# Will this change to a Trainium2 kernel pass its check?

The kernel runs 3 model parts in a row (tinyllama, hgrn, minicpm2) on the 8 cores of one Trainium2 chip. It is written with Tile and Bass and kept as a source tree under src/, which a build step joins into one file. The check builds it, runs it in the instruction-level simulator with the race detector on, and compares the outputs with a reference. The source before the change passes.

## The change

~~~diff
--- a/src/common/exchange.py
+++ b/src/common/exchange.py
@@ -68,12 +68,12 @@
         for arm in cx.tc.SwitchCoreId([mybir.EngineType.Pool], n=ARMS):
             rank = arm.logical % 8
             peer = _route(arm, rank, 0)
-            for (dst, slot, src), slots in zip(parts, arrived):
-                for to, what in zip(slot(rank), src):
-                    cc.remote_dma(to, what, remote_sem=slots, pid=peer.peer_pid, routing_id=peer.peer_routing_id, dma_engine_mask=peer.peer_dma_mask)
+            for (_, slot, src, senders), slots in zip(parts, arrived):
+                if rank < senders:
+                    cc.remote_dma(slot(rank), src, remote_sem=slots, pid=peer.peer_pid, routing_id=peer.peer_routing_id, dma_engine_mask=peer.peer_dma_mask)
             if rank == 0:
-                for (dst, slot, src), slots in zip(parts, arrived):
-                    engines = len(src) * sum(bin(_route(arm, r, 0).peer_dma_mask).count("1") for r in range(8))
+                for (dst, _, _, senders), slots in zip(parts, arrived):
+                    engines = sum(bin(_route(arm, r, 0).peer_dma_mask).count("1") for r in range(senders))
                     cc.wait_inc(slots, engines, acquire=[dst])
         self._sent(name)
 def _route(arm, sender, receiver):
--- a/src/minicpm2/finish.py
+++ b/src/minicpm2/finish.py
@@ -4,16 +4,9 @@
 def run(cx):
     nc, x = cx.nc, cx["x4_all"]
     recv, landing = cx["recv3"], cx["landing"]
-    groups = [slice(32 * i, 32 * i + SEQS) for i in range(4)]
-    last = (recv[:], lambda r: [recv[rows, r] for rows in groups], [cx["part3"][rows] for rows in groups])
-    before = (landing[:], lambda r: [landing[:, r]], [cx["y1_own"][:].rearrange("p g c -> p (g c)")])
-    cx.exchange.send_to_rank0("y2", [last, before])
+    before = cx["y1_own"][:].rearrange("p g c -> p (g c)")
+    cx.exchange.send_to_rank0("y2", [(recv[:], lambda r: recv[:, r], cx["part3"][:], 8), (landing[:], lambda r: landing[:, r], before, OWNERS)])
     yield
-    out = cx.outs[1].rearrange("(g p) (r c) -> g p r c", p=128, r=OWNERS)
-    for arm in cx.tc.SwitchCoreId([mybir.EngineType.SP], n=128):
-        if arm.logical % 8 == 0:
-            for g in range(3):
-                nc.sync.dma_start(out=out[g], in_=landing[:, :OWNERS, g * 256 : g * 256 + 256])
     ps = cx.bank([128, 384], F32, (1,))
     def add(r):
         nc.tensor.matmul(ps[:], lhsT=cx["ident"][:], rhs=recv[:, r, :], start=r == 0, stop=r == 7)
@@ -27,6 +20,11 @@
     y = cx.tile("y2", [128, 384], BF16)
     nc.vector.tensor_copy(y[:], ps[:])
     for i in range(4):
-        nc.sync.dma_start(out=cx.outs[2][:, i * 384 : i * 384 + 384], in_=y[32 * i : 32 * i + SEQS, :])
+        nc.scalar.dma_start(out=cx.outs[2][:, i * 384 : i * 384 + 384], in_=y[32 * i : 32 * i + SEQS, :])
+    out = cx.outs[1].rearrange("(g p) (r c) -> g p r c", p=128, r=OWNERS)
+    for arm in cx.tc.SwitchCoreId([mybir.EngineType.SP], n=128):
+        if arm.logical % 8 == 0:
+            for g in range(3):
+                nc.sync.dma_start(out=out[g], in_=landing[:, :OWNERS, g * 256 : g * 256 + 256])
     yield
 
--- a/src/minicpm2/mix.py
+++ b/src/minicpm2/mix.py
@@ -15,8 +15,7 @@
     nc.vector.tensor_copy(pT[:], ps[:])
     nc.scalar.copy(p_new[:SEQS], new[:])
     yield
-    out = cx.bank([128, 6, 64], F32, (6,))
-    nc.vector.memset(out[:], 0.0)
+    out = cx["mixed3"]
     for q in range(6):
         for k in range(BLOCKS + 1):
             for i in range(4):
--- a/src/minicpm2/mlp.py
+++ b/src/minicpm2/mlp.py
@@ -4,6 +4,8 @@
 from src.minicpm2.qkv import gained
 def up(cx):
     nc = cx.nc
+    out = cx.live["down3"] = cx.bank([128, 384], F32, (0,))
+    nc.vector.memset(out[:], 0.0)
     h, scale = gained(cx, cx["x4_all"], "minicpm2_g_m", "h4")
     gate, lift = (cx.bank([SEQS, HIDDEN], F32, (n,)) for n in (4, 5))
     for k in range(KT):
@@ -13,15 +15,14 @@
     side, hid = cx.tile("side3", [SEQS, HIDDEN], BF16), cx.tile("hid3", [SEQS, HIDDEN], BF16)
     nc.scalar.activation(out=side[:], in_=gate[:], func=ACT.Silu, scale=scale[:])
     nc.vector.scalar_tensor_tensor(out=hid[:], in0=lift[:], scalar=scale[:], in1=side[:], op0=ALU.mult, op1=ALU.mult)
+    yield
     ps = cx.bank([120, 4, SEQS], BF16, (6,))
     for k in range(4):
         transpose.to_bank(cx, ps[:, k, :], [(0, hid[:, k * 120 : k * 120 + 120])])
     nc.vector.tensor_copy(cx.tile("hidT3", [120, 4, SEQS], BF16)[:], ps[:])
     yield
 def down(cx):
-    nc, hid = cx.nc, cx["hidT3"]
-    ps = cx.bank([128, 384], F32, (0,))
-    nc.vector.memset(ps[:], 0.0)
+    nc, hid, ps = cx.nc, cx["hidT3"], cx["down3"]
     for i in range(4):
         for k in range(4):
             nc.tensor.matmul(ps[32 * i : 32 * i + SEQS, :], lhsT=hid[:, k, :], rhs=cx.stream.ktile("wd3", k)[:, i * 384 : i * 384 + 384], start=k == 0, stop=k == 3)
--- a/src/minicpm2/scores.py
+++ b/src/minicpm2/scores.py
@@ -3,6 +3,8 @@
 from src.minicpm2.config import PAIRS, ROWS
 def run(cx):
     nc, kT, qz = cx.nc, cx["kT3"], cx["qz"]
+    mixed = cx.live["mixed3"] = cx.bank([128, 6, 64], F32, (6,))
+    nc.vector.memset(mixed[:], 0.0)
     ps = cx.bank([ROWS, 1024], F32, (2,))
     for lo, hi in ((0, 512), (512, 641)):
         for j in range(PAIRS):
--- a/src/schedule.py
+++ b/src/schedule.py
@@ -124,20 +124,24 @@
     some(few, 1)
     some(turning, 2)
     go(few)
+    stored = finish1.store(cx, C, (0, 1))
+    some(turning, 6)
+    some(stored, 2)
+    go(finish2.reduce(cx, TAIL, TAIL, 6))
     some(scale, 1)
-    up, stored = mlp2.up(cx, B, (3, 4), scale), finish1.store(cx, C, (0, 1))
-    some(turning, 2)
-    some(stored, 2)
+    up = mlp2.up(cx, B, (3, 4), scale)
     some(up, 2)
-    go(finish2.reduce(cx, TAIL, TAIL, 6), turning, stored)
+    go(turning, stored)
     return up
 def minicpm2(cx, b):
     asking, scored, mixed = qkv3.run(cx), scores.run(cx), mix.run(cx)
     cx.stream.hold(some(asking, 1))
     cx.stream.feed("wgu3")
-    go(project2.run(cx, BODY, C, 6), asking)
+    d = project2.run(cx, BODY, C, 6)
+    some(d, 2)
+    go(asking)
     some(scored, 1)
-    go(b, scored)
+    go(d, b, scored)
     cx.stream.feed("wd3")
     go(mlp2.down(cx, B, (4, 5, 7)), mixed)
     scale = mlp2.row(cx, BODY)
@@ -145,14 +149,9 @@
     go(mlp2.up(cx, BODY, (2, 3), scale))
     go(project3.run(cx), mlp2.down(cx, BODY, (4, 5, 6)), mlp2.down(cx, A, (4, 5, 6)))
     raised = mlp3.up(cx)
-    some(raised, 12)
-    go(finish2.reduce(cx, B, B, 2))
-    finish2.turn(cx, B, 3)
-    go(raised, mlp3.down(cx), finish2.reduce(cx, BODY, BODY, 2), finish2.reduce(cx, A, A, 1))
-    finish2.turn(cx, C, 3)
-    finish2.turn(cx, A, 4)
-    last = finish3.run(cx)
-    some(last, 1)
-    matmul.keep_warm(cx, 10240, 5)
-    go(last)
+    some(raised, 13)
+    go(finish2.reduce(cx, B, B, 2), raised, mlp3.down(cx), finish2.reduce(cx, BODY, BODY, 2), finish2.reduce(cx, A, A, 1))
+    for chunk, bank in ((B, 3), (C, 4), (A, 5)):
+        finish2.turn(cx, chunk, bank)
+    go(finish3.run(cx))
 
~~~

## Review

The change alters the exchange, the finish, the PSUM bank order and the schedule. What does src/common/exchange.py do around send_to_rank0: which semaphores, which wait counts, and which senders?

~~~text
$ cat -n src/common/exchange.py | sed -n '1,80p'
1	from concourse import mybir
2	from concourse.replica_groups import get_cc_xor_peer_info
3	from src.common.ctx import F32
4	GROUPS = [list(range(8))]
5	ARMS = 256
6	FROM_ALL = "recv3"
7	SLOTS = 64
8	LOOSE = 6
9	ROWS = "R p f -> S p R f"
10	class Exchange:
11	    def __init__(self, cx, groups):
12	        self.cx, self.groups, self.at, self.todo, self.unread = cx, groups, -1, [], {}
13	        self._open_next()
14	    def _open_next(self):
15	        self.at += 1
16	        if self.at == len(self.groups):
17	            return
18	        cx, group = self.cx, self.groups[self.at]
19	        self.todo = [name for name, _ in group]
20	        self._settle()
21	        landing = [self._landing(*tile) for _, tiles in group for tile in tiles]
22	        slots = SLOTS if self.at == 0 else 2 * len(group)
23	        self.opening = cx.tc.collective(replica_groups=GROUPS, shared_outs=landing, sems=slots, stream=f"group{self.at % 2}")
24	        self.cc = self.opening.__enter__()
25	        self.free = list(self.cc.sems)
26	    def _landing(self, buffer, chunk, shape, dtype):
27	        tile = self.cx.tile(buffer, shape, dtype, chunk)
28	        if buffer == FROM_ALL:
29	            self.cx.nc.gpsimd.memset(tile[:], 0.0)
30	        return tile[:]
31	    def _sent(self, name):
32	        assert self.todo.pop(0) == name, name
33	        if not self.todo:
34	            self.opening.__exit__(None, None, None)
35	            self._open_next()
36	    def _settle(self, loose=LOOSE):
37	        self.free_sources(*list(self.unread)[: max(len(self.unread) - loose, 0)])
38	    def free_sources(self, *names):
39	        for name in names:
40	            if name in self.unread:
41	                cc, slot, count, sources = self.unread.pop(name)
42	                cc.wait_inc(slot, count, acquire_for_writing=sources, block_collective=True)
43	    def finish(self):
44	        self._settle(0)
45	    def hold(self, instruction):
46	        cx = self.cx
47	        gate = cx.nc.gpsimd.memset(cx.tile("tiny", [1, 1], F32)[:], 0.0)
48	        how = mybir.DependencyInfo(mybir.DependencyClass.Sync, mybir.DependencyReason.DATA)
49	        cx.tc.add_manual_dep(gate.ins, instruction.ins.name, how, reason="one exchange after the other")
50	    def send(self, name, parts, form="repeat"):
51	        assert self.todo[0] == name, (self.todo, name)
52	        self._settle()
53	        cc, arrived, read = self.cc, self.free.pop(), self.free.pop()
54	        total = 0
55	        for dst, src, pattern in parts:
56	            total += cc.remote_dma_broadcast_einops(dst, src, remote_sem=arrived, local_sem=read, **{form: pattern})
57	        cc.wait_inc(arrived, total, acquire=[dst for dst, _, _ in parts])
58	        count = len(parts) * self.cx.nc.gpsimd.remote_dma_broadcast_local_sem_inc
59	        self.unread[name] = (cc, read, count, [src for _, src, _ in parts])
60	        self._sent(name)
61	    def send_192(self, name, full, half, sent_full, sent_half):
62	        self.send(name, [(full, sent_full, ROWS), (half[0:64, 1:9], sent_half, ROWS), (half[64:128, 0:8], sent_half, ROWS)])
63	    def send_words(self, name, dst, src):
64	        self.send(name, [(dst[:].bitcast(F32), src[:].bitcast(F32), ROWS)])
65	    def send_to_rank0(self, name, parts):
66	        assert self.todo[0] == name, (self.todo, name)
67	        cx, cc, arrived = self.cx, self.cc, [self.free.pop() for _ in parts]
68	        for arm in cx.tc.SwitchCoreId([mybir.EngineType.Pool], n=ARMS):
69	            rank = arm.logical % 8
70	            peer = _route(arm, rank, 0)
71	            for (dst, slot, src), slots in zip(parts, arrived):
72	                for to, what in zip(slot(rank), src):
73	                    cc.remote_dma(to, what, remote_sem=slots, pid=peer.peer_pid, routing_id=peer.peer_routing_id, dma_engine_mask=peer.peer_dma_mask)
74	            if rank == 0:
75	                for (dst, slot, src), slots in zip(parts, arrived):
76	                    engines = len(src) * sum(bin(_route(arm, r, 0).peer_dma_mask).count("1") for r in range(8))
77	                    cc.wait_inc(slots, engines, acquire=[dst])
78	        self._sent(name)
79	def _route(arm, sender, receiver):
80	    return get_cc_xor_peer_info(arm.logical - arm.logical % 8 + sender, sender ^ receiver, node_id_4=arm.node_id_4)
~~~

The lines show one semaphore per part, a wait at lines 74-77 on rank 0 over eight senders, and a memset of recv3 at line 29. How does src/schedule.py order the generators and the banks they are given?

~~~text
$ cat -n src/schedule.py | sed -n '1,80p'
1	from concourse import bass, mybir
2	from src.common import arena, consts, matmul, vectors
3	from src.common.chunks import A, ALL, B, BODY, C, TAIL
4	from src.common.ctx import BF16, F32, Ctx
5	from src.common.exchange import Exchange
6	from src.common.stream import Stream
7	from src.common.weave import run as go, some
8	from src.tinyllama import plan as p1, inputs, qkv as qkv1, attention, project as project1, mlp as mlp1, finish as finish1
9	from src.hgrn import plan as p2, gates, scan, project as project2, mlp as mlp2, finish as finish2
10	from src.minicpm2 import plan as p3, cache, qkv as qkv3, scores, mix, project as project3, mlp as mlp3, finish as finish3
11	LOADS = vectors.LOADS + p1.LOADS + p2.LOADS + p3.LOADS
12	BUFFERS = consts.BUFFERS + p1.BUFFERS + p2.BUFFERS + p3.BUFFERS + [b for load in LOADS for b in load.buffers()]
13	EXCHANGES = p1.EXCHANGES | p2.EXCHANGES | p3.EXCHANGES
14	GROUPS = (
15	    ("mixA", "mixB", "xg1A", "xg1 sums A", "mixC", "xg1B", "xg1 sums B", "xg1C", "xg1 sums C"),
16	    (
17	        "part1A", "y0A", "y0 sums A", "part1B", "part1C", "y0B", "y0 sums B", "zA", "y0C", "y0 sums C", "zB", "xg2A",
18	        "xg2 sums A", "zT", "xg2T", "xg2 sums T", "xg2B", "xg2 sums B", "zD", "part2T", "x3",
19	    ),
20	    ("xg2D", "xg2 sums D", "part2B", "m", "x4", "part2D", "part2A", "y2"),
21	)
22	UP, DOWN = (6, 0, 1, 2), (3, 4, 5)
23	ORDERED = {getattr(mybir.EngineType, e) for e in ("PE", "Activation", "DVE", "Pool", "SP")}
24	def run(tc, ins, outs):
25	    places = arena.solve(BUFFERS)
26	    with tc.tile_pool(name="arena", bufs=1) as sbuf, tc.psum_pool(name="banks", bufs=1) as psum:
27	        cx = Ctx(tc, dict(ins), outs, sbuf, psum, places)
28	        owned = bass.ds((cx.pid % 6) * 256, 256)
29	        for name in ("hgrn_w_o", "minicpm2_w_o"):
30	            cx.ins[name + "_own"] = cx.ins[name][:, owned]
31	        for name in vectors.OWNED:
32	            cx.ins[name + "_own"] = cx.ins[name][owned]
33	        cx.ins["tinyllama_x_own"] = cx.ins["tinyllama_x"][:, bass.ds(cx.pid * 256, 256)]
34	        cx.stream = Stream(cx, LOADS)
35	        with tc.manual_schedule(engines=ORDERED):
36	            start(cx)
37	            tinyllama(cx)
38	            minicpm2(cx, hgrn(cx))
39	            cx.exchange.finish()
40	def start(cx):
41	    consts.warm(cx)
42	    consts.identity(cx, "ident", BF16)
43	    consts.identity(cx, "ident32", F32)
44	    inputs.load(cx)
45	    cx.stream.feed("vec_rows", "wo1")
46	    cx.stream.feed("wgu1", count=4)
47	    cx.stream.feed("x_own", "own_rows", "bias_o")
48	    cx.stream.feed("wgu1", count=3)
49	    cx.stream.depth = 3
50	    cx.exchange = Exchange(cx, [[(name, EXCHANGES[name]) for name in group] for group in GROUPS])
51	def tinyllama(cx):
52	    consts.build(cx)
53	    qkv1.prepare(cx)
54	    matmul.keep_warm(cx, 7168, 4)
55	    woven = attention.run(cx)
56	    some(woven, 1)
57	    vectors.turn(cx)
58	    gates.prepare(cx)
59	    a, b, c = (project1.run(cx, chunk, n) for n, chunk in enumerate(ALL))
60	    cx.stream.hold(some(a, 1))
61	    cx.stream.feed("wgu1", count=2)
62	    go(a, woven)
63	    some(b, 3)
64	    up, scale = mlp1.up_by_rows(cx, A, (3, 4, 5)), mlp1.row(cx, A)
65	    cx.stream.hold(some(up, 1))
66	    cx.stream.feed("wgu1", "wd1", "wg2", "wp2")
67	    go(b)
68	    some(up, 6)
69	    some(scale, 1)
70	    some(up, 3)
71	    go(scale)
72	    scale = mlp1.row(cx, B)
73	    some(up, 2)
74	    some(scale, 1)
75	    some(up, 2)
76	    go(scale, up)
77	    up, scale = mlp1.up(cx, B, UP), mlp1.row(cx, C)
78	    some(up, 1)
79	    some(c, 3)
80	    some(up, 1)
~~~

schedule.py lines 23 and 35 keep five engines in program order. Which calls, banks and steps stand in the remaining lines of schedule.py, where the change moves work?

~~~text
$ cat -n src/schedule.py | sed -n '80,159p'
80	    some(up, 1)
81	    go(c, up)
82	    cx.stream.feed("wgu2")
83	    go(mlp1.down(cx, A, DOWN))
84	    some(scale, 1)
85	    up, summed = mlp1.up(cx, C, UP, scale), finish1.reduce(cx, A, 3)
86	    for piece in range(3):
87	        last = some(up, 1)
88	        p2.finish_gates(cx, piece)
89	    cx.stream.hold(last)
90	    some(summed, 1)
91	    p2.finish_gates(cx, 3)
92	    go(summed)
93	def hgrn(cx):
94	    cx.stream.feed("wgu2_rest", "wd2")
95	    go(mlp1.down(cx, B, DOWN))
96	    for piece in (4, 5):
97	        p2.finish_gates(cx, piece)
98	    go(mlp1.down(cx, C, DOWN))
99	    gated, summed = gates.run(cx, A, (6, 0, 1, 2, 4)), finish1.reduce(cx, B, 5)
100	    some(gated, 2)
101	    some(summed, 1)
102	    go(gated, summed, scan.run(cx, A, [A]))
103	    stored = finish1.store(cx, A, (3, 5))
104	    some(stored, 2)
105	    go(finish1.reduce(cx, C, 3))
106	    gated = gates.run(cx, B, (6, 0, 1, 2, 4))
107	    cx.stream.hold(some(gated, 1))
108	    cx.stream.feed("wq3", "k_past")
109	    go(gated, scan.run(cx, B, [B]))
110	    a, sent, up = project2.run(cx, A, A, 3), scan.run(cx, C, [TAIL, BODY]), mlp2.up(cx, A, (3, 4), mlp2.row(cx, A))
111	    some(a, 2)
112	    gated = gates.run(cx, C, (5, 6, 0, 1, 2))
113	    some(gated, 2)
114	    go(a, gated)
115	    some(sent, 1)
116	    qkv3.prepare(cx)
117	    go(stored, finish1.store(cx, B, (3, 5)))
118	    some(up, 2)
119	    projected, turning = project2.run(cx, TAIL, C, 6), cache.turn(cx, (2, 5))
120	    cx.stream.hold(some(projected, 1))
121	    cx.stream.feed("v_past", "wp3")
122	    go(projected, up, project2.run(cx, B, B, 5), sent)
123	    few, scale = mlp2.few(cx, TAIL, (0, 1)), mlp2.row(cx, B)
124	    some(few, 1)
125	    some(turning, 2)
126	    go(few)
127	    some(scale, 1)
128	    up, stored = mlp2.up(cx, B, (3, 4), scale), finish1.store(cx, C, (0, 1))
129	    some(turning, 2)
130	    some(stored, 2)
131	    some(up, 2)
132	    go(finish2.reduce(cx, TAIL, TAIL, 6), turning, stored)
133	    return up
134	def minicpm2(cx, b):
135	    asking, scored, mixed = qkv3.run(cx), scores.run(cx), mix.run(cx)
136	    cx.stream.hold(some(asking, 1))
137	    cx.stream.feed("wgu3")
138	    go(project2.run(cx, BODY, C, 6), asking)
139	    some(scored, 1)
140	    go(b, scored)
141	    cx.stream.feed("wd3")
142	    go(mlp2.down(cx, B, (4, 5, 7)), mixed)
143	    scale = mlp2.row(cx, BODY)
144	    some(scale, 1)
145	    go(mlp2.up(cx, BODY, (2, 3), scale))
146	    go(project3.run(cx), mlp2.down(cx, BODY, (4, 5, 6)), mlp2.down(cx, A, (4, 5, 6)))
147	    raised = mlp3.up(cx)
148	    some(raised, 12)
149	    go(finish2.reduce(cx, B, B, 2))
150	    finish2.turn(cx, B, 3)
151	    go(raised, mlp3.down(cx), finish2.reduce(cx, BODY, BODY, 2), finish2.reduce(cx, A, A, 1))
152	    finish2.turn(cx, C, 3)
153	    finish2.turn(cx, A, 4)
154	    last = finish3.run(cx)
155	    some(last, 1)
156	    matmul.keep_warm(cx, 10240, 5)
157	    go(last)
~~~

The lines show that project2.run for BODY names bank 6 (schedule.py 138), as mix.py 18 does, and that the change allocates the mix bank in scores.py. At which yield does hgrn/project.py take and last use its bank?

~~~text
$ cat -n src/hgrn/project.py | sed -n '1,50p'
1	from src.common import matmul, residual
2	from src.common.chunks import within
3	from src.common.ctx import F32
4	from src.tinyllama.project import kept
5	def run(cx, chunk, whole, bank):
6	    nc, n = cx.nc, chunk.n
7	    y = cx["y0" + whole.name][:, :, within(chunk, whole)]
8	    ps = cx.bank([128, 2, n], F32, (bank,))
9	    nc.tensor.matmul(ps[:], lhsT=cx["ident"][:], rhs=y, start=True, stop=False)
10	    for m in range(2):
11	        nc.tensor.matmul(ps[:, m], lhsT=cx.stream.arrived["bias_o"][0][:, m * 128 : m * 128 + 128], rhs=cx["ones_row"][:, :n], start=False, stop=False)
12	    targets = [(ps[:, m], lambda k, m=m: cx.stream.ktile("wp2", k)[:, m * 128 : m * 128 + 128]) for m in range(2)]
13	    last = matmul.accumulate(cx, targets, ktiles(cx["z_full" + chunk.name], cx["z_half" + chunk.name]), first=False)
14	    yield last
15	    residual.gather(cx, chunk, kept(cx, chunk, ps, "hgrn_g_m", "xg2", "xn2"), "xg2")
16	    yield
17	    residual.send_sums(cx, chunk, "xg2")
18	    yield
19	def ktiles(full, half):
20	    return [(k, full[:, k, :]) for k in range(8)] + [(8 + j, half[:, 2 * j + 1, :]) for j in range(4)]
~~~

project.py reads bank 6 only in its second step through kept at line 15, which some(d, 2) reaches before scores. Which bank, tiles and yields do reduce and turn of src/hgrn/finish.py use, now that turn B is deferred?

~~~text
$ cat -n src/hgrn/finish.py | sed -n '1,50p'
1	from src.common import norm, residual, transpose
2	from src.common.chunks import TAIL, within
3	from src.common.ctx import ACT, BF16, F32
4	def reduce(cx, part, whole, bank):
5	    y = cx.live.get("y1") or cx.tile("y1", [128, 2, 384], BF16)
6	    old = cx["xn2" + whole.name][:, :, within(part, whole)]
7	    residual.reduce_received(cx, cx["recv2" + part.name], old, y[:, :, part.lo : part.lo + part.n], (bank,))
8	    if part is TAIL:
9	        _send_tail(cx, y[:, :, part.lo : part.lo + part.n])
10	    yield
11	def _send_tail(cx, y):
12	    nc = cx.nc
13	    x3, sq = cx["x3"], cx.tile("sq", [128, 2, 24], BF16)
14	    nc.vector.tensor_copy(x3[:, 0:48].rearrange("p (m t) -> p m t", m=2), y)
15	    nc.scalar.activation(out=sq[:], in_=y, func=ACT.Square)
16	    norm.square_sums(cx, sq[:], x3[0:24, 48:50].bitcast(F32), (7,))
17	    cx.exchange.send_words("x3", cx["x3_all"], x3)
18	def turn(cx, chunk, bank):
19	    nc, ps = cx.nc, cx.bank([128, 256], BF16, (bank,))
20	    own = cx.live.get("y1_own") or cx.tile("y1_own", [128, 3, 256], BF16)
21	    for m in range(2):
22	        transpose.to_bank(cx, ps, [(m * 128, cx["y1"][:, m, chunk.lo : chunk.lo + 128])])
23	    nc.scalar.copy(own[:, chunk.lo // 128, :], ps[:])
~~~

Which bank rings and yields does src/hgrn/mlp.py use in up, down, row and few, between the two ends of the mix bank?

~~~text
$ cat -n src/hgrn/mlp.py | sed -n '1,80p'
1	from src.common import glu, matmul, norm, pipeline
2	from src.common.ctx import ACT, ALU, BF16, F32
3	from src.hgrn.config import D, KT, OWNERS
4	def row(cx, whole, on_pool=True):
5	    return norm.gathered_row(cx, cx["sums_allxg2" + whole.name][:OWNERS], D, "row4", (7,), whole.name, on_pool)
6	def up(cx, part, ring, scale=()):
7	    x, n = cx["xg2_all" + part.name], part.n
8	    hid = cx.tile("hid2", [128, 4, n], BF16, part.name)
9	    ktiles = [(k, x[:, k // 2, (k % 2) * n : (k % 2) * n + n]) for k in range(KT)]
10	    for i in (0, 2):
11	        ps = cx.bank([128, 2, 2, n], F32, ring)
12	        for j in range(2):
13	            for side in range(2):
14	                at = side * 512 + (i + j) * 128
15	                last = matmul.accumulate(cx, [(ps[:, j, side], lambda k, at=at: cx.stream.ktile("wgu2", k, "wgu2_rest")[:, at : at + 128])], ktiles)
16	            if j == 0:
17	                yield last
18	        for _ in scale:
19	            pass
20	        glu.gated(cx, ps[:], cx["row4" + part.name][:], hid[:, i : i + 2, :])
21	        yield last
22	def down(cx, part, ring):
23	    hid, n = cx["hid2" + part.name], part.n
24	    out = cx.tile("part2", [128, 8, 2, n], BF16, part.name)
25	    cx.nc.gpsimd.memset(out[:, OWNERS:], 0.0)
26	    def weights(s, m, k):
27	        at = s * 256 + m * 128
28	        return cx.stream.ktile("wd2", k)[:, at : at + 128]
29	    used = [hid, *cx.stream.arrived["wd2"]]
30	    pipeline.sums(cx, "down2", [128, 2, n], ring, OWNERS, [(k, hid[:, k, :]) for k in range(4)], weights, used, (out, lambda s: out[:, s]))
31	    yield
32	    _send(cx, part, out)
33	    yield
34	def _send(cx, part, out):
35	    recv = cx["recv2" + part.name]
36	    cx.exchange.send("part2" + part.name, [(recv[:], out[:].rearrange("p s m t -> p s (m t)"), "R p S f -> S p R f")], form="rearrange")
37	def few(cx, part, banks):
38	    nc, x, n, scale = cx.nc, cx["xg2_all" + part.name], part.n, row(cx, part)
39	    hid = cx.tile("hid2", [128, 4, n], BF16, part.name)
40	    ktiles = [(k, x[:, k // 2, (k % 2) * n : (k % 2) * n + n]) for k in range(KT)]
41	    ps = cx.bank([128, 2, 4, n], F32, (banks[0],))
42	    for tile in range(8):
43	        side, i = tile // 4, tile % 4
44	        if tile in (1, 7):
45	            next(scale)
46	        at = side * 512 + i * 128
47	        last = matmul.accumulate(cx, [(ps[:, side, i], lambda k: cx.stream.ktile("wgu2", k, "wgu2_rest")[:, at : at + 128])], ktiles)
48	    by = cx["row4" + part.name][:].unsqueeze(1).to_broadcast([128, 8, n])
49	    pre, side = cx.tile("pre", [128, 2, 4, n], F32), cx.tile("side", [128, 4, n], BF16)
50	    nc.vector.tensor_tensor(out=pre[:].rearrange("p s i t -> p (s i) t"), in0=ps[:].rearrange("p s i t -> p (s i) t"), in1=by, op=ALU.mult)
51	    nc.scalar.activation(out=side[:], in_=pre[:, 0], func=ACT.Silu)
52	    nc.vector.tensor_tensor(out=hid[:], in0=side[:], in1=pre[:, 1], op=ALU.mult)
53	    yield last
54	    out = cx.tile("part2", [128, 8, 2, n], BF16, part.name)
55	    nc.gpsimd.memset(out[:, OWNERS:], 0.0)
56	    ps = cx.bank([128, OWNERS, 2, n], F32, (banks[1],))
57	    for s in range(OWNERS):
58	        for m in range(2):
59	            at = s * 256 + m * 128
60	            matmul.accumulate(cx, [(ps[:, s, m], lambda k: cx.stream.ktile("wd2", k)[:, at : at + 128])], [(k, hid[:, k, :]) for k in range(4)])
61	    nc.vector.tensor_copy(out[:, :OWNERS], ps[:])
62	    _send(cx, part, out)
63	    yield
~~~

How do the three functions in src/common/norm.py pick the ring that they pass to cx.bank, and who reads the bank?

~~~text
$ cat -n src/common/norm.py | sed -n '1,70p'
1	from concourse import mybir
2	from src.common.ctx import ALU, F32, I32
3	EPS = 1e-6
4	def scale_columns(cx, sums, dim):
5	    nc, shape = cx.nc, list(sums.shape)
6	    mean = cx.tile("tiny", shape, F32)
7	    nc.vector.tensor_scalar(out=mean[:], in0=sums, scalar1=1.0 / dim, scalar2=EPS, op0=ALU.mult, op1=ALU.add)
8	    return rsqrt(cx, mean)
9	def inverse_root(cx, sums, dim):
10	    nc, (rows, n) = cx.nc, sums.shape
11	    lifted, out = cx.tile("tiny", [rows, n], F32), cx.tile("tiny", [rows, n], F32)
12	    nc.gpsimd.tensor_scalar(out=lifted[:], in0=sums, scalar1=dim * EPS, scalar2=None, op0=ALU.add)
13	    nc.gpsimd.tensor_tensor(out=out[:], in0=lifted[:], in1=cx["power"][:rows].to_broadcast([rows, n]), op=ALU.pow)
14	    return out
15	def rsqrt(cx, x):
16	    nc, shape = cx.nc, list(x.shape)
17	    guess, y0 = cx.tile("tiny", shape, I32), cx.tile("tiny", shape, I32)
18	    nc.vector.tensor_scalar(out=guess[:], in0=x[:].bitcast(I32), scalar1=1, scalar2=None, op0=ALU.logical_shift_right)
19	    nc.vector.tensor_scalar(out=y0[:], in0=guess[:], scalar1=-1.0, scalar2=float(0x5F1FFFF9), op0=ALU.mult, op1=ALU.add)
20	    y = y0[:].bitcast(F32)
21	    for slope, top in ((0.703952253, 0.703952253 * 2.38924456), (0.5, 1.5)):
22	        square, rest, better = (cx.tile("tiny", shape, F32) for _ in range(3))
23	        nc.vector.tensor_tensor(out=square[:], in0=y, in1=y, op=ALU.mult)
24	        nc.vector.scalar_tensor_tensor(out=rest[:], in0=square[:], scalar=-slope, in1=x[:], op0=ALU.mult, op1=ALU.mult)
25	        nc.vector.scalar_tensor_tensor(out=better[:], in0=rest[:], scalar=top, in1=y, op0=ALU.add, op1=ALU.mult)
26	        y = better[:]
27	    return better
28	def row_broadcast(cx, scale, name, ring, chunk="", by=1.0):
29	    nc, n = cx.nc, scale.shape[0]
30	    ps = cx.bank([128, n], F32, ring)
31	    nc.tensor.matmul(ps[:], lhsT=scale[:].to_broadcast([n, 128]), rhs=cx["ident32"][:n, :n], start=True, stop=True)
32	    out = cx.tile(name, [128, n], F32, chunk)
33	    nc.scalar.mul(out[:], ps[:], by)
34	    return out
35	def gathered_row(cx, sums, dim, name, ring, chunk, on_pool=True):
36	    nc, (senders, tokens) = cx.nc, sums.shape
37	    ps = cx.bank([tokens, 1], F32, ring)
38	    nc.tensor.matmul(ps[:], lhsT=sums, rhs=cx["ones32"][:senders, 0:1], start=True, stop=True)
39	    if on_pool:
40	        scale, by = cx.tile("tiny", [tokens, 1], F32), dim**0.5
41	        lifted = cx.tile("tiny", [tokens, 1], F32)
42	        nc.vector.tensor_scalar(out=lifted[:], in0=ps[:], scalar1=dim * EPS, scalar2=None, op0=ALU.add)
43	        nc.gpsimd.tensor_tensor(out=scale[:], in0=lifted[:], in1=cx["power"][:tokens], op=ALU.pow)
44	    else:
45	        scale, by = scale_columns(cx, ps[:], dim), 1.0
46	    yield
47	    row_broadcast(cx, scale, name, ring, chunk, by)
48	    yield
49	def square_sums(cx, squares, out, ring):
50	    nc, m, tokens = cx.nc, squares.shape[1], squares.shape[2]
51	    ps = cx.bank([tokens, 1], F32, ring)
52	    for i in range(m):
53	        nc.tensor.matmul(ps[:], lhsT=squares[:, i], rhs=cx["ones"][:], start=i == 0, stop=i == m - 1)
54	    nc.vector.tensor_copy(out, ps[:])
55	def total(cx, parts):
56	    out = cx.tile("tiny", [parts.shape[0], parts.shape[2]], F32)
57	    cx.nc.vector.tensor_reduce(out=out[:], in_=parts.rearrange("p r n -> p n r"), axis=mybir.AxisListType.X, op=ALU.add)
58	    return out
~~~

schedule.py gives up and down of B the rings (3, 4) and (4, 5, 7), and mlp.py line 5 gives row bank 7; none of these names bank 6. At which yields does src/minicpm2/cache.py take banks 2 and 5, since the change advances it six steps at once?

~~~text
$ cat -n src/minicpm2/cache.py | sed -n '1,40p'
1	from src.common import transpose
2	from src.common.ctx import BF16
3	from src.minicpm2.config import BLOCKS, PAIRS
4	from src.minicpm2.plan import past
5	def turn(cx, ring):
6	    nc = cx.nc
7	    kT = cx.tile("kT3", [128, PAIRS, 642], BF16)
8	    for j in range(PAIRS):
9	        ps = cx.bank([128, BLOCKS * 128], BF16, ring)
10	        for two in range(2):
11	            blocks = [(k * 128, past(cx, "k_past", 2 * j + two, k)) for k in range(BLOCKS)]
12	            transpose.to_bank(cx, ps, blocks, at=two * 64)
13	        (nc.scalar.copy if j % 2 else nc.vector.tensor_copy)(kT[:, j, 0:640], ps[:])
14	        yield
~~~

Open: x3 now goes out before row and up of B, so group 2 landings open earlier. Group 2 opens on Pool before row B's pow at norm.py 43, while PE turns the rest of k_past after row B. How does src/common/arena.py place buffers, and by which lifetimes does it let two share bytes?

~~~text
$ cat -n src/common/arena.py | sed -n '1,80p'
1	import random
2	from src.common.timeline import STAGE
3	LIMIT = 207 * 1024
4	ALIGN = 32
5	TRIES = 4000
6	def solve(buffers):
7	    rows = []
8	    for name, size, first, last, *slots in buffers:
9	        step, slots = -(-size // ALIGN) * ALIGN, slots[0] if slots else 1
10	        rows.append((step * slots, name, STAGE[first], STAGE[last], step, slots))
11	    assert len({r[1] for r in rows}) == len(rows), "two buffers share a name"
12	    tops = []
13	    for seed in range(TRIES):
14	        shuffle = random.Random(seed)
15	        weight = {r[1]: r[0] * (r[3] - r[2] + 2) * shuffle.uniform(0.4, 1.0) for r in rows}
16	        places, top = _place(sorted(rows, key=lambda r: (-weight[r[1]], r[1])))
17	        if top <= LIMIT:
18	            return places
19	        tops.append(top)
20	    raise AssertionError(f"no room: {min(tops)}; needed by stage {_needed(rows)}")
21	def _place(rows):
22	    placed, places = [], {}
23	    for total, name, first, last, step, slots in rows:
24	        at = 0
25	        for low, high in sorted((o, o + t) for o, t, f, l in placed if f <= last and first <= l):
26	            if at + total <= low:
27	                break
28	            at = max(at, high)
29	        placed.append((at, total, first, last))
30	        places[name] = (at, step, slots)
31	    return places, max(o + t for o, t, _, _ in placed)
32	def _needed(rows):
33	    return {stage: sum(r[0] for r in rows if r[2] <= n <= r[3]) for stage, n in STAGE.items()}
~~~

arena.py lines 20-31 let buffers share bytes where stage spans do not meet. What does src/minicpm2/plan.py state for recv3, landing and the other buffers of the last layer?

~~~text
$ cat -n src/minicpm2/plan.py | sed -n '1,80p'
1	from src.common.ctx import BF16
2	from src.common.stream import Load, by_ktiles
3	from src.hgrn.plan import rows_192
4	from src.minicpm2.config import BLOCKS, KT, PAIRS, SEQS
5	BUFFERS = [
6	    ("kT3", PAIRS * 642 * 2, "tail", "scores"),
7	    ("h3", KT * 24 * 2, "qkv3", "qkv3"), ("flat3", 1280, "qkv3", "qkv3"), ("angles3", 128, "proj2", "qkv3"),
8	    ("rot3", 1024, "qkv3", "qkv3", 3), ("turned3", 512, "qkv3", "qkv3"), ("new_v", 128, "proj2", "mix"),
9	    ("qz", 1880, "proj2", "scores"), ("own3", 48, "proj2", "mix"), ("spread3", 48, "mix", "mix"),
10	    ("p3", 1284, "scores", "mix"), ("pT3", 720, "mix", "mix"), ("p_new", 144, "proj2", "mix"),
11	    ("m4", 768, "mix", "mix"), ("mA", 48, "mix", "fin3"), ("mB", 48, "mix", "fin3"),
12	    ("m_full", 384, "qkv3", "proj3"), ("m_half", 448, "qkv3", "proj3"),
13	    ("xn3", 192, "proj3", "proj3"), ("sq3", 96, "proj3", "proj3"), ("x4", 100, "proj2", "fin3"), ("x4_all", 832, "qkv3", "fin3"),
14	    ("h4", KT * 24 * 2, "up3", "up3"), ("side3", 960, "up3", "up3"), ("hid3", 960, "up3", "up3"), ("hidT3", 192, "up3", "up3"),
15	    ("part3", 768, "up3", "fin3"), ("y2", 768, "fin3", "fin3"), ("recv3", 6144, "qkv3", "fin3"), ("landing", 12288, "qkv3", "fin3"), ("y1_own", 1536, "mix", "fin3"),
16	]
17	STEP = 3
18	def _past(name):
19	    def piece(b):
20	        def fill(ins, t):
21	            return [(t[:], ins[name].rearrange("b h (p k) e -> p (b h) (k e)", k=BLOCKS)[:, b : b + STEP])]
22	        return [128, STEP, BLOCKS * 64], fill
23	    return [piece(b) for b in range(0, SEQS, STEP)]
24	def past(cx, name, b, k):
25	    return cx.stream.arrived[name][b // STEP][:, b % STEP, k * 64 : k * 64 + 64]
26	def _down(ins, t):
27	    w = ins["minicpm2_w_down"].rearrange("(k p) n -> p k n", p=120)
28	    return [(t[:, k, at : at + 512], w[:, k, at : at + 512]) for k in range(4) for at in range(0, 1536, 512)]
29	LOADS = [
30	    Load("k_past", "gatesB", "tail", _past("minicpm2_k_past")),
31	    Load("wq3", "gatesB", "qkv3", by_ktiles(KT, 320, 4, lambda ins: [(at, ins["minicpm2_w_" + x]) for at, x in ((0, "q"), (192, "k"), (256, "v"))])),
32	    Load("v_past", "tail", "mix", _past("minicpm2_v_past")),
33	    Load("wp3", "tail", "proj3", rows_192("minicpm2_w_o_own")),
34	    Load("wgu3", "qkv3", "up3", by_ktiles(KT, 960, 1, lambda ins: [(0, ins["minicpm2_w_gate"]), (480, ins["minicpm2_w_up"])])),
35	    Load("wd3", "mix", "up3", [([120, 4, 1536], _down)]),
36	]
37	EXCHANGES = {
38	    "m": [("m_full", "", [128, 8, SEQS], BF16), ("m_half", "", [128, 9, SEQS], BF16)],
39	    "x4": [("x4_all", "", [128, 8, 50], BF16)],
40	    "y2": [("recv3", "", [128, 8, 384], BF16), ("landing", "", [128, 8, 768], BF16)],
41	}
~~~

minicpm2/plan.py gives the spans. What does src/common/timeline.py name as stage order?

~~~text
$ cat -n src/common/timeline.py | sed -n '1,30p'
1	NAMES = (
2	    "in", "attn",
3	    "proj",
4	    "upA", "upB", "downA", "upC",
5	    "downB",
6	    "gatesA",
7	    "gatesB",
8	    "proj2",
9	    "tail",
10	    "qkv3", "scores", "mix", "proj3",
11	    "up3", "fin3",
12	)
13	STAGE = {name: n for n, name in enumerate(NAMES)}
14	FIRST, LAST = NAMES[0], NAMES[-1]
~~~

What does src/tinyllama/project.py do in kept, and on which engine does it read bank 6?

~~~text
$ cat -n src/tinyllama/project.py | sed -n '1,40p'
1	from src.common import matmul, residual
2	from src.common.ctx import ACT, BF16, F32
3	from src.tinyllama.config import KT
4	def run(cx, chunk, bank):
5	    nc, mix, own, n = cx.nc, cx["mix_all" + chunk.name], cx.stream.arrived["x_own"][0], chunk.n
6	    ps = cx.bank([128, 2, n], F32, (bank,))
7	    for m in range(2):
8	        nc.tensor.matmul(ps[:, m], lhsT=own[:, chunk.lo // 128, m * 128 : m * 128 + 128], rhs=cx["ident"][:], start=m == 0, stop=False)
9	    targets = [(ps[:, m], lambda k, m=m: cx.stream.ktile("wo1", k)[:, m * 128 : m * 128 + 128]) for m in range(2)]
10	    ktiles = [(k, mix[:, k // 2, (k % 2) * n : (k % 2) * n + n]) for k in range(KT)]
11	    yield matmul.accumulate(cx, targets, ktiles[:1], first=False, last=False)
12	    last = matmul.accumulate(cx, targets, ktiles[1:], first=False)
13	    sent = kept(cx, chunk, ps, "tinyllama_g_m", "xg1", "xn1")
14	    yield last
15	    residual.gather(cx, chunk, sent, "xg1")
16	    yield
17	    residual.send_sums(cx, chunk, "xg1")
18	    yield
19	def kept(cx, chunk, ps, gain, name, to):
20	    nc, n = cx.nc, chunk.n
21	    sent = residual.with_gain(cx, chunk, ps[:], gain, name)
22	    sq, xn = cx.tile("sq", [128, 2, n], BF16, name + chunk.name), cx.tile(to, [128, 2, n], F32, chunk.name)
23	    nc.scalar.activation(out=sq[:], in_=ps[:], func=ACT.Square)
24	    nc.scalar.copy(xn[:], ps[:])
25	    return sent
~~~

tinyllama/project.py lines 21-24 read bank 6, lines 23-24 on scalar, in a step ahead of scores. Placement is still open: no line gives arena offsets.

## Verdict

1. The change sends x3 before row and up of B, takes bank 6 early, delays send_sums of BODY past scores, and sends one DMA per part from each rank below that part's sender count.
2. Banks: kept (project.py 21-24) reads bank 6 before the scores memset, and down, row and up use rings (4, 5, 7), 7 and (3, 4), so 6 is free until mix.
3. Each count sums masks over the ranks that send; the increment inside remote_dma was not read, so that stays open. finish.py reads landing slots below OWNERS.
4. Main risk: sending x3 closes its group of GROUPS, and _open_next places recv3 and landing, whose spans start at stage qkv3, with a Pool memset of recv3. k_past ends at tail, so they may share bytes.
5. Before, the Pool pow of row B (norm.py 43) preceded this. Now it follows; PE's row_broadcast waits for that pow, and the last four k_past turns stand behind it on PE. Pool would wait for those turns: a cycle.
6. Overlap was not computed; it is likely, since new landings start at qkv3. Deadlock is likely.

Forecast: deadlock.

## The check

~~~text
tile_stack_tinyllama_hgrn_minicpm2.py: 42 modules, 1584 lines
E   concourse.bass_interp.DeadlockException: Deadlock detected!
E   Tile recv30_3549 (needed by I-3550, InstMemset from src/common/exchange.py:29) is waiting for a slot of tag 'offset=97600 bytes=6144 bufs=1 align_bytes=32' of pool 'arena' (bufs=1); live tiles on the bytes of that tag's free slots: k_past.70_2612.
E   If tiles on the same bytes must be live at the same time, give one of them other bytes, for example with offset= or a larger ring window.
Core 0 deadlocked waiting for tile slot recv30_3549 (space=SB, bytes=786432, tag=Some("offset=97600 bytes=6144 bufs=1 align_bytes=32_arena_95")) in I-3550
(cores stuck: [0]; every core's waits and its program are in check.log)
1 failed
~~~

## Finding the cause

The result answers that the build found a cycle: the memset of recv3 at exchange.py 29 waits for k_past.7. Which instructions does each engine stand at in check.log, and does PE stand at row_broadcast or at up while Pool stands at that memset?

~~~text
$ grep -rnE 'wait|stuck|blocked|norm.py|cache.py:1[0-9]|I-35[45][0-9]' check.log
2:Core 0, ins I-3552, InstRemoteDMABroadcastHostgenTriggerAnt from src/common/exchange.py:24 deadlocked waiting for instruction I-3550, InstMemset from src/common/exchange.py:29 to complete in instruction I-3552
3:Core 0, ins I-3553, InstRegisterAlu from src/common/exchange.py:24 deadlocked waiting for instruction I-3552, InstRemoteDMABroadcastHostgenTriggerAnt from src/common/exchange.py:24 to start in instruction I-3553
4:Core 0, ins I-3559, InstTensorTensor from src/common/norm.py:43 deadlocked waiting for instruction I-3553, InstRegisterAlu from src/common/exchange.py:24 to start in instruction I-3559
5:Core 0, ins I-3611, InstMatmult from src/common/norm.py:31 deadlocked waiting for instruction I-3559, InstTensorTensor from src/common/norm.py:43 to complete in instruction I-3611
6:Core 0, ins I-3613, InstActivation from src/common/norm.py:33 deadlocked waiting for instruction I-3611, InstMatmult from src/common/norm.py:31 to complete in instruction I-3613
7:Core 0, ins I-3616, InstTensorTensor from src/common/glu.py:11 deadlocked waiting for instruction I-3613, InstActivation from src/common/norm.py:33 to complete in instruction I-3616
8:Core 0, ins I-3617, InstActivation from src/common/glu.py:12 deadlocked waiting for instruction I-3616, InstTensorTensor from src/common/glu.py:11 to complete in instruction I-3617
9:Core 0, ins I-3617, InstActivation from src/common/glu.py:12 deadlocked waiting for instruction I-3613, InstActivation from src/common/norm.py:33 to start in instruction I-3617
10:Core 0, ins I-3618, InstTensorTensor from src/common/glu.py:13 deadlocked waiting for instruction I-3617, InstActivation from src/common/glu.py:12 to complete in instruction I-3618
11:Core 0, ins I-3618, InstTensorTensor from src/common/glu.py:13 deadlocked waiting for instruction I-3616, InstTensorTensor from src/common/glu.py:11 to complete in instruction I-3618
12:Core 0, ins I-3620, InstMatmult from src/common/transpose.py:6 deadlocked waiting for instruction I-3611, InstMatmult from src/common/norm.py:31 to start in instruction I-3620
13:Core 0, ins I-3621, InstMatmult from src/common/transpose.py:6 deadlocked waiting for instruction I-3620, InstMatmult from src/common/transpose.py:6 to start in instruction I-3621
14:Core 0, ins I-3622, InstMatmult from src/common/transpose.py:6 deadlocked waiting for instruction I-3621, InstMatmult from src/common/transpose.py:6 to start in instruction I-3622
15:Core 0, ins I-3622, InstMatmult from src/common/transpose.py:6 deadlocked waiting for instruction I-3620, InstMatmult from src/common/transpose.py:6 to start in instruction I-3622
16:Core 0, ins I-3623, InstMatmult from src/common/transpose.py:6 deadlocked waiting for instruction I-3621, InstMatmult from src/common/transpose.py:6 to start in instruction I-3623
17:Core 0, ins I-3623, InstMatmult from src/common/transpose.py:6 deadlocked waiting for instruction I-3620, InstMatmult from src/common/transpose.py:6 to start in instruction I-3623
[cut]
~~~

The lines show the pow (I-3559) behind the opening (I-3553), PE's row_broadcast (I-3611) waiting for the pow, and the transposes from I-3620 behind it. Which engines and tiles does src/common/glu.py use in gated, which up calls before the rest of k_past is turned?

~~~text
$ grep -rnE . src/common/glu.py
1:from src.common.ctx import ACT, ALU, BF16, F32
2:def silu_scaled(cx, ps, scale, out):
3:    nc, (rows, n) = cx.nc, ps.shape
4:    pre = cx.tile("pre", [128, n], F32)
5:    nc.vector.tensor_tensor(out=pre[:rows], in0=ps, in1=scale, op=ALU.mult)
6:    nc.scalar.activation(out=out, in_=pre[:rows], func=ACT.Silu)
7:def gated(cx, ps, scale, out):
8:    nc, (_, m, _, n) = cx.nc, ps.shape
9:    pre, side = cx.tile("pre", [128, m, 2, n], F32), cx.tile("side", [128, m, n], BF16)
10:    by = scale.unsqueeze(1).to_broadcast([128, 2 * m, n])
11:    nc.vector.tensor_tensor(out=pre[:].rearrange("p m s t -> p (m s) t"), in0=ps.rearrange("p m s t -> p (m s) t"), in1=by, op=ALU.mult)
12:    nc.scalar.activation(out=side[:], in_=pre[:, :, 0], func=ACT.Silu)
13:    nc.vector.tensor_tensor(out=out, in0=side[:], in1=pre[:, :, 1], op=ALU.mult)
14:def gated_split(cx, ps, scale, out):
15:    nc, n = cx.nc, ps.shape[1]
16:    pre, lift, side = cx.tile("pre", [64, n], F32), cx.tile("lift", [64, n], BF16), cx.tile("side", [64, n], BF16)
17:    nc.vector.tensor_tensor(out=pre[:], in0=ps[0:64], in1=scale[0:64], op=ALU.mult)
18:    nc.scalar.activation(out=side[:], in_=pre[:], func=ACT.Silu)
19:    nc.vector.tensor_tensor(out=lift[:], in0=ps[64:128], in1=scale[64:128], op=ALU.mult)
20:    nc.vector.tensor_tensor(out=out, in0=side[:], in1=lift[:], op=ALU.mult)
~~~

Pool stands at the memset, then the pow (I-3559), and glu.py gated uses vector and scalar. Does the build order everything, and does the run pass, once the pow precedes the opening?

The message names recv3, whose memset at exchange.py 29 (I-3550) waits for k_past.7 on its bytes. In hgrn of schedule.py the change puts the x3 send of finish2.reduce ahead of some(scale, 1). The send opens group 2, so the memset and the opening stand on Pool ahead of the pow of row B (norm.py 43, I-3559). PE's row_broadcast (norm.py 31, I-3611) in up B waits for that pow, and the transposes from I-3620 wait behind it. The rest of cache.turn stands after the first two steps of up, with 8 of PAIRS pairs done, and k_past.7 is among what its remaining steps read. Pool thus waits for PE and PE for Pool. Before the change, some(scale, 1) came ahead of the reduce. Putting the first step of row B back before the reduce should break the cycle and leaves x3 ahead of up.

~~~diff
--- a/src/schedule.py
+++ b/src/schedule.py
@@ -127,8 +127,8 @@
     stored = finish1.store(cx, C, (0, 1))
     some(turning, 6)
     some(stored, 2)
+    some(scale, 1)
     go(finish2.reduce(cx, TAIL, TAIL, 6))
-    some(scale, 1)
     up = mlp2.up(cx, B, (3, 4), scale)
     some(up, 2)
     go(turning, stored)
~~~

The build should order the kernel: the pow precedes the memset on Pool, so PE reaches the last k_past transposes without waiting for that memset. The run likely passes; the remaining doubt is the arrival count of the single DMA per part, because the increment in remote_dma was not read.

~~~text
tile_stack_tinyllama_hgrn_minicpm2.py: 42 modules, 1584 lines
Relative error of output 0 in the simulator: 5.338e-03
Relative error of output 1 in the simulator: 7.073e-03
Relative error of output 2 in the simulator: 7.207e-03
1 passed
~~~

The fix was run again with one part left out at a time (lines of the changed kernel):
- src/schedule.py:130: needed; without it: E   concourse.bass_interp.DeadlockException: Deadlock detected!
- src/schedule.py:131: not needed, the check passes without it.

What is left of the fix, which passes:

~~~diff
--- a/src/schedule.py
+++ b/src/schedule.py
@@ -127,6 +127,7 @@
     stored = finish1.store(cx, C, (0, 1))
     some(turning, 6)
     some(stored, 2)
+    some(scale, 1)
     go(finish2.reduce(cx, TAIL, TAIL, 6))
     some(scale, 1)
     up = mlp2.up(cx, B, (3, 4), scale)
~~~

## Why

The build fails with a deadlock from Tile's scheduler. In `hgrn` of src/schedule.py the change puts `finish2.reduce` for TAIL, whose x3 send opens group 2, ahead of the first step of row B. On Pool the memset of `recv3` (exchange.py 29) then precedes the pow of row B (norm.py 43). The memset waits for `k_past.7`, which lies on its bytes; PE's matmul in `row_broadcast` (norm.py 31) waits for the pow, and the remaining transposes of `cache.turn`, some reading `k_past.7`, come after that matmul on PE. With `some(scale, 1)` before the reduce the check passed; the fix without that line deadlocked again.

In the source before the change and in the version that passed, the pow of row B came ahead of the `recv3` memset on Pool; in the version that failed it came behind.

Read before the verdict: src/common/exchange.py:1-80, src/schedule.py:1-80, src/schedule.py:80-159, src/hgrn/project.py:1-50, src/hgrn/finish.py:1-50, src/hgrn/mlp.py:1-80, src/common/norm.py:1-70, src/minicpm2/cache.py:1-40, src/common/arena.py:1-80, src/minicpm2/plan.py:1-80, src/common/timeline.py:1-30, src/tinyllama/project.py:1-40.
